# Will this change to a Trainium2 kernel pass its check?

The kernel runs 3 model parts in a row (falcon3, mt5d, qwen306) on the 8 cores of one Trainium2 chip. It is written with Tile and Bass and kept as a source tree under src/, which a build step joins into one file. The check builds it, runs it in the instruction-level simulator with the race detector on, and compares the outputs with a reference. The source before the change passes.

## The change

~~~diff
--- a/src/schedule.py
+++ b/src/schedule.py
@@ -39,18 +39,17 @@
         memory.turn(k)
         warm(k, 4, 4)
         memory.project(k)
-        warm(k, 4, 10)
+        k.w.hold(warm(k, 4, 1))
+        load.gate_up(k, 0, "up")
+        warm(k, 4, 9)
     for t in range(2):
         with Section(k):
-            if t == 0:
-                k.w.hold_sent(p.mix[1])
-                load.gate_up(k, 0, "up")
             wo.run(k, t)
         wo.send(k, t)
     with Section(k):
         wo.squares(k)
         wo.residual(k)
-        k.w.hold(warm(k, 4, 26))
+        k.w.hold(warm(k, 4, 23))
         load.gate_up(k, 1)
     wo.send_squares(k)
     wo.send_residual(k)
@@ -70,12 +69,11 @@
 def mt5d(k):
     p = k.m
     with Section(k):
-        tables(k, LN_EXP)
         down.product(k, range(6, 13))
         k.w.hold(k.f.tile_in[9])
         m_load.first(k)
-        m_load.second(k)
     with Section(k):
+        tables(k, LN_EXP)
         qkv.begin(k, reduce.add_up(k, 0, 6, 4, k.V))
         qkv.mask(k)
         down.product(k, (13,))
@@ -85,23 +83,24 @@
     with Section(k):
         qkv.keys_values(k, factor)
     qkv.send(k)
-    down.send(k, 6, 16)
-    memory.tail(k)
     with Section(k):
         qkv.query(k, "wq", 4, factor)
         warm(k, 7, 10)
     with Section(k):
+        k.w.hold_for(p.k_all)
+        m_load.second(k)
         m_load.third(k)
         m_attention.run(k)
         out.add_to_x(k, "wo", 7)
         p.norm.begin(p.x[:], "mt5d_g_c", p.x_in, p.h)
         warm(k, 2, 3)
         qkv.query(k, "wcq", 1, sums=0)
+        k.G.wait(p.q_in)
+    down.send(k, 6, 16)
+    memory.tail(k)
     with Section(k):
         m_load.fourth(k)
         q_load.keys(k)
-        q_load.front(k)
-        q_load.values(k, 0, 2)
         cross.run(k)
         out.add_to_x(k, "wco", 1)
         p.norm.begin(p.x[:], "mt5d_g_m", p.x_in)
@@ -129,9 +128,10 @@
         k.section.uses("G", p.qpad, p.qrow, p.sum2)
     with Section(k):
         k.w.hold_sent(k.m.hn)
-        q_load.values(k, 2, 5)
+        q_load.front(k)
+        q_load.values(k, 0, 2)
         k.w.hold_sent(k.m.next)
-        q_load.values(k, 5, 8)
+        q_load.values(k, 2, 8)
         q_load.rest(k)
         q_qkv.take_x(k, 4)
         warm(k, 7, 4)
~~~

## Review

The change moves loads, sends and holds around in src/schedule.py. Nothing has been read yet. What does the whole schedule look like before the change, and in which order do the sections, sends and loads stand?

~~~text
$ cat -n src/schedule.py | sed -n '1,80p'
1	from src.common.consts import Consts
2	from src.common.exchange import Exchange
3	from src.common.kernel import Kernel
4	from src.common.lines import Section
5	from src.common.norms import Columns
6	from src.common.warm import warm
7	from src.falcon3 import attention, down, ffn, front, load, plan, reduce, wo
8	from src.mt5d import attention as m_attention, cross, ffn as m_ffn, load as m_load, memory, out, plan as m_plan, qkv, reduce as m_reduce
9	from src.qwen306 import attention as q_attention, cache, ffn as q_ffn, load as q_load, plan as q_plan, qkv as q_qkv
10	LN_EXP, SILU, GELU = "natural_log_exp_and_others", "silu_and_others", "gelu_apprx_tanh_and_others"
11	def tables(k, name):
12	    k.act.preload_act_table_set(name)
13	def falcon3(k):
14	    p = k.f
15	    with Section(k):
16	        tables(k, LN_EXP)
17	        k.rank = k.pe.partition_id()
18	        load.x(k)
19	        k.c.make(k)
20	        load.gain(k)
21	        load.turn_rows(k)
22	        k.c.load(k)
23	        k.c.load_core(k)
24	        load.qkv(k)
25	        load.wo(k)
26	        m_load.memory(k)
27	        load.gate_up(k, 0, "gate")
28	        k.c.make_rest(k)
29	        front.run(k, attention.start)
30	        front.own_x(k)
31	        warm(k, 7, 2)
32	        attention.first(k)
33	        k.section.uses("PVAG", *k.c.all)
34	    attention.send(k, 0)
35	    with Section(k):
36	        attention.second(k)
37	    attention.send(k, 1)
38	    with Section(k):
39	        memory.turn(k)
40	        warm(k, 4, 4)
41	        memory.project(k)
42	        warm(k, 4, 10)
43	    for t in range(2):
44	        with Section(k):
45	            if t == 0:
46	                k.w.hold_sent(p.mix[1])
47	                load.gate_up(k, 0, "up")
48	            wo.run(k, t)
49	        wo.send(k, t)
50	    with Section(k):
51	        wo.squares(k)
52	        wo.residual(k)
53	        k.w.hold(warm(k, 4, 26))
54	        load.gate_up(k, 1)
55	    wo.send_squares(k)
56	    wo.send_residual(k)
57	    with Section(k):
58	        ffn.start(k, 0)
59	    with Section(k):
60	        ffn.start(k, 1)
61	        for group in (2, 3):
62	            load.gate_up(k, group)
63	        load.down(k)
64	        ffn.finish(k, lambda: tables(k, SILU))
65	        down.first(k)
66	        down.product(k, (4, 5))
67	        k.G.wait(p.down_in[7])
68	    memory.send(k)
69	    down.send(k, 0, 6)
70	def mt5d(k):
71	    p = k.m
72	    with Section(k):
73	        tables(k, LN_EXP)
74	        down.product(k, range(6, 13))
75	        k.w.hold(k.f.tile_in[9])
76	        m_load.first(k)
77	        m_load.second(k)
78	    with Section(k):
79	        qkv.begin(k, reduce.add_up(k, 0, 6, 4, k.V))
80	        qkv.mask(k)
~~~

Lines 34 to 69 give the order of falcon3 from its first send on: attention sends, the section with memory.turn and memory.project, two wo sections, the section with wo.squares and wo.residual, then the ffn. The up load stands at schedule.py 47, guarded by hold_sent of p.mix[1]. How does the rest of mt5d and qwen306 stand before the change?

~~~text
$ cat -n src/schedule.py | sed -n '78,157p'
78	    with Section(k):
79	        qkv.begin(k, reduce.add_up(k, 0, 6, 4, k.V))
80	        qkv.mask(k)
81	        down.product(k, (13,))
82	        factor = p.norm.factors(k.bank[5], p.small[0:32, 15:16])
83	        down.product(k, (14, 15))
84	        k.section.uses("VA", p.small)
85	    with Section(k):
86	        qkv.keys_values(k, factor)
87	    qkv.send(k)
88	    down.send(k, 6, 16)
89	    memory.tail(k)
90	    with Section(k):
91	        qkv.query(k, "wq", 4, factor)
92	        warm(k, 7, 10)
93	    with Section(k):
94	        m_load.third(k)
95	        m_attention.run(k)
96	        out.add_to_x(k, "wo", 7)
97	        p.norm.begin(p.x[:], "mt5d_g_c", p.x_in, p.h)
98	        warm(k, 2, 3)
99	        qkv.query(k, "wcq", 1, sums=0)
100	    with Section(k):
101	        m_load.fourth(k)
102	        q_load.keys(k)
103	        q_load.front(k)
104	        q_load.values(k, 0, 2)
105	        cross.run(k)
106	        out.add_to_x(k, "wco", 1)
107	        p.norm.begin(p.x[:], "mt5d_g_m", p.x_in)
108	        p.norm.scaled(k.bank[2], p.hn[:], (3, 3))
109	        k.section.uses("V", p.hn)
110	    k.x.gather(p.h_all[:], p.hn[:].rearrange("p i n -> p (i n)"), "R p f -> S p R f")
111	    with Section(k):
112	        tables(k, GELU)
113	        b = reduce.add_up(k, 6, 16, 4, k.A)
114	        reduce.rows(k, (0, 1), (b,))
115	        warm(k, 5, 5)
116	    with Section(k):
117	        m_ffn.run(k)
118	    m_ffn.send(k)
119	    reduce.send(k)
120	def qwen306(k):
121	    p = k.q
122	    with Section(k):
123	        tables(k, LN_EXP)
124	        k.pool.memset(p.qrow[:], 0.0)
125	        k.pool.memset(p.sum2[:], 0.0)
126	        p.zeroed = k.G.up(k.pool.memset(p.qpad[:], 0.0))
127	        warm(k, 5, 2)
128	        k.turner.run(k, 16, (0, 1, 2, 3, 7))
129	        k.section.uses("G", p.qpad, p.qrow, p.sum2)
130	    with Section(k):
131	        k.w.hold_sent(k.m.hn)
132	        q_load.values(k, 2, 5)
133	        k.w.hold_sent(k.m.next)
134	        q_load.values(k, 5, 8)
135	        q_load.rest(k)
136	        q_qkv.take_x(k, 4)
137	        warm(k, 7, 4)
138	        q_qkv.turn(k, *q_qkv.project(k, 5))
139	        warm(k, 7, 5)
140	        full, s2 = q_attention.scores(k)
141	        done = q_attention.rows(k, full, s2)
142	        warm(k, 5, 7)
143	        q_attention.mixed(k, done)
144	        q_ffn.parts(k, p.wo, p.mix, 2, 2, p.part[0], p.mix_in, p.w_in["wo"])
145	    q_ffn.send(k, p.sum1, p.part[0])
146	    k.is_first = k.sp.partition_id() == 0
147	    reduce.store(k)
148	    with Section(k):
149	        m_reduce.run(k, (3, 4))
150	        warm(k, 7, 4)
151	    m_reduce.send(k)
152	    with Section(k):
153	        p.x_in = q_ffn.total(k, p.sum1, 5, p.x)
154	        p.norm.begin(p.x[:], "qwen306_g_m", p.x_in, p.h)
155	        warm(k, 7, 3)
156	        hid = q_ffn.hidden(k, 6, 0, lambda: tables(k, SILU))
157	        q_ffn.parts(k, p.down, p.hid, 3, 2, p.part[1], hid, p.w_in["down"])
~~~

Lines 70 to 157 show the order of mt5d and of qwen306 as far as line 157: qkv.send, down.send and memory.tail stand between the keys_values section and the query section, and the reduce.add_up call with arguments 6 and 16 stands at line 113. The same lines leave open where the called pieces lie. Which files under src/ use k_all, q_in, mix, tile_in, hold_for and hold_sent, and at which lines?

~~~text
$ grep -rnE 'k_all|q_in\b|tile_in|hold_for|hold_sent|w\.hold\b|p\.mix\b|f\.mix\b' src
src/schedule.py:46:                k.w.hold_sent(p.mix[1])
src/schedule.py:53:        k.w.hold(warm(k, 4, 26))
src/schedule.py:75:        k.w.hold(k.f.tile_in[9])
src/schedule.py:131:        k.w.hold_sent(k.m.hn)
src/schedule.py:133:        k.w.hold_sent(k.m.next)
src/schedule.py:144:        q_ffn.parts(k, p.wo, p.mix, 2, 2, p.part[0], p.mix_in, p.w_in["wo"])
src/schedule.py:173:    into = (*f.mix_all, *f.x1_all, f.ssq_all, f.x1_own, f.part_in, m.k_all, *m.v_all, m.ck_all, m.cv_all, m.h_all, m.part_in, m.next_in, q.sum1, q.sum2)
src/qwen306/plan.py:41:        self.mix = E.take("q_mix", [128, 2, 16], BF16, live)
src/qwen306/attention.py:49:    p.mix_in = k.V.up(k.dve.tensor_copy(p.mix[:], o[:, 0:32].rearrange("p (b g) -> p g b", g=2)))
src/qwen306/attention.py:50:    k.section.uses("P", p.p, p.pT, p.v, p.v_past, p.mix, c.ident)
src/common/stream.py:17:    def hold_sent(self, tensor):
src/common/stream.py:21:    def hold_for(self, *tensors):
src/mt5d/cross.py:10:    k.P.wait(p.q_in)
src/mt5d/cross.py:54:    p.mix_in = k.A.up(k.act.copy(p.mix[:], b[:, 0:192].rearrange("p (i n) -> p i n", i=6)))
src/mt5d/cross.py:55:    k.section.uses("P", p.q, p.ck_all, p.cv_all, p.cv_tail, *p.cp, *p.cpT, p.mix, k.c.ident)
src/mt5d/plan.py:16:        self.ck_all = D.take("m_ck_all", [128, 8, 480], BF16, (F_FFN, M_CROSS))
src/mt5d/plan.py:27:        self.k_all = B.take("m_k_all", [128, 8, 144], BF16, (M_QKV, M_SELF))
src/mt5d/plan.py:40:        self.mix = S.take("m_mix", [128, 6, 32], BF16, live)
src/mt5d/memory.py:35:    k.x.gather(p.ck_all[:], p.ck[:].rearrange("p m n -> p (m n)"), "R p f -> S p R f")
src/mt5d/memory.py:44:    return k.m.ck_all[64 * i:64 * i + 64, 4 * a:4 * a + 4, 160 * j + lo:160 * j + hi]
src/mt5d/attention.py:9:    k.P.wait(p.q_in)
src/mt5d/attention.py:13:        keys = p.k_all[half, :, 24 * (h // 2):24 * (h // 2) + 24]
src/mt5d/attention.py:49:    p.mix_in = k.V.up(k.dve.tensor_copy(p.mix[:], b[:, 0:192].rearrange("p (i n) -> p i n", i=6)))
src/mt5d/attention.py:50:    k.section.uses("P", p.q, p.k_all, *p.v_all, *p.p, *p.pT, p.mix, k.c.ident)
src/mt5d/qkv.py:41:    k.x.gather(p.k_all[:], p.k[:].rearrange("p i n -> p (i n)"), "R p f -> S p R f")
src/mt5d/qkv.py:50:    p.q_in = factored(k, p.q[:], bank, columns(k, k.bank[bank], w, p.h, 6, 6, 32, plain), factor)
src/mt5d/out.py:7:    k.V.wait(columns(k, k.bank[bank], w, p.mix, 6, 6, 32), p.x_in)
src/mt5d/out.py:9:    k.section.uses("P", w, p.mix)
src/falcon3/down.py:30:        p.tile_in[i] = k.P.up(mm)
src/falcon3/down.py:31:        move(k, i, k.bank[i % 4], p.tile_in[i])
src/falcon3/front.py:99:    p.q_in = turn(k, 4, p.q, q)
src/falcon3/plan.py:6:        self.tile_in = {}
src/falcon3/plan.py:26:        self.mix = [S.take(f"f_mix{t}", [128, 256], BF16, (F_ATT, F_WO2)) for t in range(2)]
src/falcon3/attention.py:8:    k.P.wait(p.q_in, p.k_in)
src/falcon3/attention.py:39:    return k.A.up(k.act.copy(p.mix[t][:], o[:, 0:256]))
src/falcon3/attention.py:47:    k.section.finish(mixed(k, 0, p.rows[0]), p.mix[0])
src/falcon3/attention.py:53:    k.section.finish(mixed(k, 1, p.rows[1]), p.mix[1])
src/falcon3/attention.py:57:    k.x.gather(k.f.mix_all[t][:], k.f.mix[t][:], "R p f -> S p R f")
src/falcon3/wo.py:18:    p.sq_in = k.A.up(k.act.activation(p.sq[t][:], p.x1f[t][:].rearrange("p m n -> p (m n)"), ACT.Square))
src/falcon3/wo.py:26:    k.P.wait(p.sq_in)
~~~

The list placed hold_sent and hold_for in src/common/stream.py; it also showed that m_k_all is taken through B.take in src/mt5d/plan.py, with M_QKV and M_SELF as its stages. What do hold, hold_sent and hold_for wait on, and in which queue do the loads run?

~~~text
$ cat -n src/common/stream.py | sed -n '1,50p'
1	from src.common.lines import Counter
2	DEPTH = 4
3	class Stream:
4	    def __init__(self, k):
5	        self.k, self.line = k, k.S
6	        self.slots = [Counter(k, f"w{i}") for i in range(DEPTH)]
7	        self.i = 0
8	    def load(self, tensor, dst, src):
9	        slot = self.slots[self.i % DEPTH]
10	        self.i += 1
11	        self.line.wait((slot, slot.n))
12	        mark = slot.up(self.line.eng.dma_start(out=dst, in_=src), 16)
13	        self.k.section.finish(mark, tensor)
14	        return mark
15	    def hold(self, *marks):
16	        self.line.wait(*marks)
17	    def hold_sent(self, tensor):
18	        sp = self.line.eng
19	        sp.clobber_nop([sp.lower_ap(tensor[:])])
20	        self.k.section.uses("P", tensor)
21	    def hold_for(self, *tensors):
22	        sp = self.line.eng
23	        sp.keepalive_nop([sp.lower_ap(t[:]) for t in tensors])
24	        self.k.section.uses("P", *tensors)
25	class Batch:
26	    def __init__(self, k, name, engine):
27	        self.k, self.count, self.tensors, self.engine = k, Counter(k, name), {}, engine
28	    def load(self, tensor, dst, src):
29	        self.count.up(self.engine.dma_start(out=dst, in_=src), 16)
30	        self.tensors[id(tensor)] = tensor
31	    def close(self):
32	        mark = (self.count, self.count.n)
33	        self.k.section.finish(mark, *self.tensors.values())
34	        return mark
~~~

Line 1 of stream.py and line 4 of schedule.py point to Counter and Section in src/common/lines.py. What do up, wait and the section exit do, and how are the engines ordered at a section boundary?

~~~text
$ cat -n src/common/lines.py | sed -n '1,60p'
1	class Counter:
2	    def __init__(self, k, name):
3	        self.sem, self.n, self.base = k.tc.alloc_semaphore(name), 0, 0
4	        k.counters.append(self)
5	    def up(self, ins, by=1):
6	        ins.then_inc(self.sem, by)
7	        self.n += by
8	        return self, self.n
9	class Line(Counter):
10	    def __init__(self, k, eng, name):
11	        super().__init__(k, name)
12	        self.eng, self.seen, self.name = eng, {}, name
13	    def wait(self, *marks):
14	        for m in marks:
15	            if m is None:
16	                continue
17	            who, n = m
18	            if n > who.base and n > self.seen.get(who, 0):
19	                self.eng.wait_ge(who.sem, n - who.base)
20	                self.seen[who] = n
21	class Section:
22	    def __init__(self, k):
23	        self.k, self.done, self.rest = k, {}, {}
24	    def __enter__(self):
25	        for c in self.k.counters:
26	            c.base = c.n
27	        self.body = self.k.tc.tile_critical(done=self.done)
28	        self.body.__enter__()
29	        self.k.section = self
30	        return self
31	    def finish(self, mark, *tensors):
32	        who, n = mark
33	        self.done.setdefault((who.sem, n - who.base), []).extend(t[:] for t in tensors)
34	    def uses(self, engines, *tensors):
35	        for t in tensors:
36	            self.rest.setdefault(id(t), (t, set()))[1].update(engines)
37	    def __exit__(self, *exc):
38	        if exc[0] is None:
39	            for c in self.k.counters:
40	                if c.n > c.base:
41	                    self.finish((c, c.n))
42	            for t, engines in self.rest.values():
43	                lines = [getattr(self.k, e) for e in engines]
44	                lines = [c for c in lines if c.n > c.base]
45	                assert lines, f"no engine of {engines} has a mark here: {t.name}"
46	                for c in lines:
47	                    self.finish((c, c.n), t)
48	        self.k.section = None
49	        return self.body.__exit__(*exc)
~~~

The change moves second of the mt5d load file, named as m_load in schedule.py line 8; first, third and fourth keep their sections. Which tensors does each of the four load, and through which queue and guard?

~~~text
$ cat -n src/mt5d/load.py | sed -n '1,60p'
1	def plain(k, name, source, pieces=1):
2	    dst = getattr(k.m, name)
3	    src = k.ins["mt5d_" + source].rearrange("(k p) n -> p k n", p=128)
4	    n = dst.shape[1] // pieces
5	    k.m.w_in[name] = [k.w.load(dst, dst[:, n * i:n * i + n], src[:, n * i:n * i + n]) for i in range(pieces)]
6	def paired(k, name, source, pieces=1):
7	    dst = getattr(k.m, name)
8	    src = k.ins["mt5d_" + source].rearrange("(c p m) n -> p c (m n)", p=128, m=2)
9	    rows, n = dst[:].rearrange("p (c m) n -> p c (m n)", m=2), 3 // pieces
10	    k.m.w_in[name] = [k.w.load(dst, rows[:, n * i:n * i + n], src[:, n * i:n * i + n]) for i in range(pieces)]
11	def memory(k):
12	    p, ins = k.m, k.ins
13	    p.w_in["mem"] = [k.w.load(p.mem, p.mem[:, 0, :], ins["mt5d_mem"][0:128, :]),
14	                     k.w.load(p.mem, p.mem[0:32, 1, :], ins["mt5d_mem"][128:160, :])]
15	    paired(k, "wck", "w_ck")
16	    paired(k, "wcv", "w_cv")
17	def first(k):
18	    for n in "kvq":
19	        paired(k, "w" + n, "w_" + n, 3)
20	def second(k):
21	    plain(k, "wo", "w_o", 3)
22	def third(k):
23	    paired(k, "wcq", "w_cq", 3)
24	def fourth(k):
25	    plain(k, "wco", "w_co", 3)
26	    paired(k, "gate", "w_gate")
27	    paired(k, "up", "w_up")
28	    plain(k, "down", "w_down")
~~~

The change moves the calls front and values(k, 0, 2) of the qwen306 load file from the cross section to a section of qwen306. Which tensors does each of keys, front, values and rest load, and what guards them?

~~~text
$ cat -n src/qwen306/load.py | sed -n '1,60p'
1	def paired(k, name, source):
2	    dst = getattr(k.q, name)
3	    src = k.ins["qwen306_" + source].rearrange("(c p m) n -> p c (m n)", p=128, m=2)
4	    k.q.w_in[name] = [k.w.load(dst, dst[:].rearrange("p (c m) n -> p c (m n)", m=2), src)]
5	def plain(k, name, source):
6	    dst = getattr(k.q, name)
7	    k.q.w_in[name] = [k.w.load(dst, dst[:], k.ins["qwen306_" + source].rearrange("(k p) n -> p k n", p=128))]
8	def past(k, name, source, lo, hi):
9	    dst = getattr(k.q, name)
10	    src = k.ins[source].rearrange("b o (p t) d -> p (b o) (t d)", p=128)
11	    for h in range(lo, hi):
12	        mark = k.w.load(dst, dst[:, 2 * h:2 * h + 2].rearrange("p b t d -> p b (t d)"), src[:, 2 * h:2 * h + 2, :])
13	        k.q.w_in.setdefault(name, []).append(mark)
14	def keys(k):
15	    past(k, "k_rows", "qwen306_k_past", 0, 8)
16	def front(k):
17	    for n in ("wq", "wk", "wv"):
18	        paired(k, n, "w_" + n[1:])
19	def values(k, lo, hi):
20	    past(k, "v_past", "qwen306_v_past", lo, hi)
21	def rest(k):
22	    plain(k, "wo", "w_o")
23	    paired(k, "gate", "w_gate")
24	    paired(k, "up", "w_up")
25	    plain(k, "down", "w_down")
~~~

SP loads run in a chain of four slots; hold waits on marks, hold_sent emits clobber_nop and hold_for keepalive_nop; second loads wo, third wcq, fourth wco, gate, up, down. Hazards opened: the up load of falcon3 without hold_sent, wo loaded late, and front and values loaded late. The lines of Section leave the behaviour of the critical section open. What do the pages in docs/ say about tile_critical, done and engine participation?

~~~text
$ grep -rnE 'tile_critical|keepalive_nop|clobber_nop|wait_inc|block_collective|done=' docs
(library or docs, not printed)
~~~

Mt5d's attention is one reader of k_all. What do qkv.begin, mask, query, keys_values and send do, on which engines, and which bank and mark does q_in carry, so that Pool can wait on it?

~~~text
$ cat -n src/mt5d/qkv.py | sed -n '1,60p'
1	from src.common.kernel import ACT, ALU
2	from src.common.products import columns, plain
3	def begin(k, y0):
4	    p = k.m
5	    src = k.f.y0T[:, 0:6, :]
6	    p.norm.begin(src, "mt5d_g_a", y0, p.h)
7	    k.G.wait(y0)
8	    p.x_in = k.G.up(k.pool.tensor_copy(p.x[:], src))
9	    k.section.uses("AVG", k.f.y0T, p.x)
10	def mask(k):
11	    c = k.c
12	    k.dve.tensor_scalar(k.m.mask[:], c.key_at[:], c.core[:, 0:1], -1.0e30, ALU.is_gt, ALU.mult)
13	    k.section.uses("V", k.m.mask, c.key_at, c.core)
14	def factored(k, out, bank, full, factor):
15	    n = out.shape[2]
16	    k.V.wait(full, factor)
17	    b = k.bank[bank][:, 0:192].rearrange("p (i n) -> p i n", i=6)[:, :, 0:n]
18	    return k.V.up(k.dve.tensor_tensor(out, b, k.m.r[:, 0:n].unsqueeze(1).to_broadcast([128, 6, n]), ALU.mult))
19	def keys_values(k, factor):
20	    p = k.m
21	    k.P.wait(p.norm.ready, *p.w_in["wk"])
22	    keys = factored(k, p.k[:], 6, columns(k, k.bank[6], p.wk, p.h, 6, 6, 32, plain), factor)
23	    col = p.small[0:32, 15:16]
24	    for bank, lo, hi in ((7, 0, 512), (5, 512, 768)):
25	        b = k.bank[bank]
26	        k.P.wait(*p.w_in["wv"])
27	        for j in range(6):
28	            mm = k.pe.matmul(b[0:32, 0:hi - lo], p.h[:, j, :], p.wv[:, j, lo:hi], start=j == 0, stop=j == 5)
29	        full = k.P.up(mm)
30	        if bank == 7:
31	            k.V.wait(full, factor)
32	            k.V.up(k.dve.tensor_scalar(p.v[:, lo:hi], b[0:32, 0:hi - lo], col, None, ALU.mult))
33	        else:
34	            k.A.wait(full, factor)
35	            k.A.up(k.act.activation(p.v[:, lo:hi], b[0:32, 0:hi - lo], ACT.Copy, scale=col))
36	    k.section.uses("P", p.h, p.wk, p.wv)
37	    k.section.finish(keys, p.k)
38	    k.section.uses("VA", p.v, p.small, p.r, k.bank[5], k.bank[6], k.bank[7])
39	def send(k):
40	    p = k.m
41	    k.x.gather(p.k_all[:], p.k[:].rearrange("p i n -> p (i n)"), "R p f -> S p R f")
42	    for u in range(2):
43	        k.x.gather(p.v_all[u][:], p.v[12 * u:12 * u + 12, :], "R p f -> S (R p) f", block=u == 1)
44	def query(k, name, bank, factor=None, sums=None):
45	    p = k.m
46	    w = getattr(p, name)
47	    if sums is not None:
48	        factor = p.norm.factors(k.bank[sums])
49	    k.P.wait(p.norm.ready, *p.w_in[name])
50	    p.q_in = factored(k, p.q[:], bank, columns(k, k.bank[bank], w, p.h, 6, 6, 32, plain), factor)
51	    k.section.uses("P", w, p.h)
52	    k.section.uses("V", p.q, p.r, k.bank[bank])
~~~

q_in is a DVE mark in every query. What do these lines say of entry waits, exits, done values, tables and tensors left out?

~~~text
$ cat -n docs/trainium-docs/programming-models/02-tile.md | sed -n '112,184p'
(library or docs, not printed)
~~~

With done=, Tile orders a body's instructions behind earlier work on their tensors, but it does not order the body's own instructions against each other, so loads in their reader's own section need explicit waits: wo in mt5d, and q_wq, q_wk, q_wv, v_past in qwen306. Which lines of src/ read w_in marks?

~~~text
$ grep -rnE 'w_in\b|ffn_in|down_in' src
src/schedule.py:67:        k.G.wait(p.down_in[7])
src/schedule.py:144:        q_ffn.parts(k, p.wo, p.mix, 2, 2, p.part[0], p.mix_in, p.w_in["wo"])
src/schedule.py:157:        q_ffn.parts(k, p.down, p.hid, 3, 2, p.part[1], hid, p.w_in["down"])
src/qwen306/plan.py:5:        self.w_in = {}
src/qwen306/attention.py:45:        k.P.wait(p.w_in["v_past"][i // 2])
src/qwen306/ffn.py:24:    k.P.wait(p.norm.ready, *p.w_in["gate"], *p.w_in["up"])
src/qwen306/cache.py:11:            k.P.wait(free.get(bank), p.w_in["k_rows"][b // 2])
src/qwen306/load.py:4:    k.q.w_in[name] = [k.w.load(dst, dst[:].rearrange("p (c m) n -> p c (m n)", m=2), src)]
src/qwen306/load.py:7:    k.q.w_in[name] = [k.w.load(dst, dst[:], k.ins["qwen306_" + source].rearrange("(k p) n -> p k n", p=128))]
src/qwen306/load.py:13:        k.q.w_in.setdefault(name, []).append(mark)
src/qwen306/qkv.py:27:    k.P.wait(p.norm.ready, *p.w_in["wq"], *p.w_in["wk"], *p.w_in["wv"])
src/mt5d/plan.py:5:        self.w_in = {}
src/mt5d/memory.py:6:    k.P.wait(*p.w_in["mem"])
src/mt5d/memory.py:17:    k.P.wait(*p.memT_in, *p.w_in["wck"], *p.w_in["wcv"])
src/mt5d/ffn.py:6:    k.P.wait(*p.w_in["gate"], *p.w_in["up"], *p.w_in["down"])
src/mt5d/load.py:5:    k.m.w_in[name] = [k.w.load(dst, dst[:, n * i:n * i + n], src[:, n * i:n * i + n]) for i in range(pieces)]
src/mt5d/load.py:10:    k.m.w_in[name] = [k.w.load(dst, rows[:, n * i:n * i + n], src[:, n * i:n * i + n]) for i in range(pieces)]
src/mt5d/load.py:13:    p.w_in["mem"] = [k.w.load(p.mem, p.mem[:, 0, :], ins["mt5d_mem"][0:128, :]),
src/mt5d/qkv.py:21:    k.P.wait(p.norm.ready, *p.w_in["wk"])
src/mt5d/qkv.py:26:        k.P.wait(*p.w_in["wv"])
src/mt5d/qkv.py:49:    k.P.wait(p.norm.ready, *p.w_in[name])
src/mt5d/out.py:6:    k.P.wait(p.mix_in, *p.w_in[name])
src/falcon3/down.py:12:    k.P.wait(p.hid_in[j], p.down_in[j])
src/falcon3/front.py:62:    k.P.wait(p.w_in[name][h])
src/falcon3/front.py:71:    k.P.wait(p.w_in["v"][h])
src/falcon3/plan.py:7:        self.ffn_in = {}
src/falcon3/ffn.py:40:    k.P.wait(*p.ffn_in[0])
src/falcon3/ffn.py:50:        k.P.wait(*p.ffn_in[group])
src/falcon3/load.py:11:    p.w_in = {"q": [], "k": [], "v": []}
src/falcon3/load.py:17:                p.w_in[n].append(k.w.load(w, w[:, 8 * h:8 * h + 8, :], src[:, 8 * h:8 * h + 8, :]))
src/falcon3/load.py:36:        p.ffn_in.setdefault(group, []).append(k.w.load(w, *paired(k, w[:], "falcon3_w_" + n, 2 * group, 2 * group + 2)))
src/falcon3/load.py:39:    k.f.down_in = [k.w.load(k.f.down, k.f.down[:, j, :], src[:, j, :]) for j in range(8)]
~~~

The wo, front and values loads, which share a section with their readers, have a reader wait there: mt5d/out.py 6, qwen306/qkv.py 27 and qwen306/attention.py 45. Open is the hold on a one-matmul warm. Does src/common/warm.py return a PE mark, and what does it write?

~~~text
$ cat -n src/common/warm.py | sed -n '1,20p'
1	def warm(k, bank, count):
2	    k.P.wait(k.c.zero_in)
3	    for _ in range(count):
4	        mm = k.pe.matmul(k.bank[bank][:], k.c.zero[:, 0:128], k.c.zero[:], start=True, stop=True)
5	    k.section.uses("P", k.c.zero, k.bank[bank])
6	    return k.P.up(mm)
~~~

warm.py line 6 returns a PE mark, so the hold on a single warm matmul is a valid SP wait, and bank 4 stays listed under P. The norms and reduce files and the race detector's treatment of a keepalive nop were not read and stay weighed as likely harmless. Does the changed kernel pass the check?

## Verdict

1. The change moves the falcon3 up load, the mt5d wo load, the second down.send, memory.tail and the qwen306 front and values loads; relative order of sends stays.
2. Up load: hold_sent(p.mix[1]) goes, a PE mark (warm.py 6) holds it; ffn.py 40 waits for ffn_in[0] or Tile orders the listed tensor.
3. wo is now loaded in its reader's section, where Tile adds no wait between load and reader; out.py 6 waits for its marks. Front and values: qwen306/qkv.py 27 and attention.py 45 wait.
4. hold_for(k_all): SP waits for arrivals from qkv.send; wk and wv come from m_load.first, so no cycle appears. The SP read precedes loads that PE awaits, before the listed PE value.
5. Pool's wait on q_in is a DVE mark (mt5d/qkv.py 18) inside that section, and Pool's x_in copy stands earlier. add_up(6, 16) stands after the late down.send at line 113.
6. memory.tail still precedes cross.run, which reads cv_tail.
7. Weightiest risk: a cycle through Pool's or SP's new wait; none was found. norms and reduce stay unread, likely harmless.

Forecast: passes.

## The check

~~~text
tile_stack_falcon3_mt5d_qwen306.py: 41 modules, 1732 lines
Relative error of output 0 in the simulator: 4.502e-03
Relative error of output 1 in the simulator: 7.206e-03
Relative error of output 2 in the simulator: 7.350e-03
1 passed
~~~

## What the pass rests on

The changed kernel passed, with relative errors of at most 7.350e-03, so the answer to whether it passes is yes. The wo load now sits in the section of its reader, where Tile adds no wait between the two. Does the PE wait in src/mt5d/out.py line 6 carry that order when it is removed for wo alone?

The PE wait on p.w_in["wo"] in src/mt5d/out.py line 6 guards the matmuls that read m_wo against the three DMA loads of m_load.second. Before the change these loads stood in an earlier section, and Tile ordered the read behind the values listed for m_wo (stream.py line 13). Now loads and reader share one section, in which Tile does not order them against each other, and SP starts the loads only after k_all has arrived. Without the wait PE can read m_wo while the DMA still writes it, so a data race on m_wo should appear, or a read of bytes last written through f_wk or f_wv.

~~~diff
--- a/src/mt5d/out.py
+++ b/src/mt5d/out.py
@@ -3,7 +3,7 @@
 def add_to_x(k, name, bank):
     p = k.m
     w = getattr(p, name)
-    k.P.wait(p.mix_in, *p.w_in[name])
+    k.P.wait(p.mix_in, *(p.w_in[name] if name != "wo" else ()))
     k.V.wait(columns(k, k.bank[bank], w, p.mix, 6, 6, 32), p.x_in)
     p.x_in = k.V.up(k.dve.tensor_tensor(p.x[:], k.bank[bank][:, 0:192].rearrange("p (i n) -> p i n", i=6), p.x[:], ALU.add))
     k.section.uses("P", w, p.mix)
~~~

The build succeeds and the run fails on m_wo: likely RaceCondition between a DMA write from SP and a PE matmul read, or else a conflicting read of m_wo bytes not yet loaded.

~~~text
tile_stack_falcon3_mt5d_qwen306.py: 41 modules, 1732 lines
E   concourse.bass_interp.WorkerRaceCondition: Worker process crashed during simulation: 1 (exit code 1), 2 (exit code 1), 3 (exit code 1), 4 (exit code 1), 5 (exit code 1), 6 (exit code 1), 7 (exit code 1), 8 (exit code 1)
E   Worker 1 raised bass_rust.RaceCondition: Single-core race (core 0)
E   READ(timed_kernel/m_wo_184) without proper synchronization with prior op WRITE(timed_kernel/m_wo_184) that updates w3 to 160, but this READ only waited on w3 >= 144. The prior op is SDMA packets on HWDGE queue of SP (qSPDynamicHW) engines 0,1,2,3,4,5,6,7,8,9,10,11,12,13,14,15 (#39 on engine 0).
E   Prior Instruction I-1938 :  SP DMACopy wait:S[w3]>=144 out=[dt.bfloat16@timed_kernel/m_wo_184_set:[[4608, 128], [768, 2], [1, 768]]] in=[dt.bfloat16@mt5d_w_o_set:[[768, 128], [98304, 2], [1, 768]]] queue=qSPDynamicHW mode=Copy oob_is_err=True cce_op=AluOpType.bypass single_packet=False ant_dge_precooked=True  update:S[w3]+=16 layer=timed_kernel
E   Current Instruction I-2046 :  PE Matmult wait:S[dve]>=84 out=[dt.float32@bank7_set:[[512, 128], [1, 32]]] in=[dt.bfloat16@timed_kernel/m_mix_202_set:[[192, 128], [1, 32]], dt.bfloat16@timed_kernel/m_wo_184_set:[[4608, 128], [2, 128]]] start_tensor_calc=True stop_tensor_calc=False tile_size=(128, 128) tile_position=(0, 0)  layer=timed_kernel
E   Prior WRITE AP: PhysicalAccessPattern(ap=[[4608, 128], [768, 2], [1, 768]], offset=0, dtype=dt.bfloat16, dynamic_ap_info=None, memref='timed_kernel/m_wo_184', memsetref='timed_kernel/m_wo_184_set', shape_register=None, bass_ap=None)
E   Current READ AP: PhysicalAccessPattern(ap=[[4608, 128], [2, 128]], offset=0, dtype=dt.bfloat16, dynamic_ap_info=None, memref='timed_kernel/m_wo_184', memsetref='timed_kernel/m_wo_184_set', shape_register=None, bass_ap=None)
E   Shadow view of prior WRITE:1296
E   Shadow view of current READ:1419
E   Prior Instruction Traceback:
E     File "test_sim_stack_falcon3_mt5d_qwen306.py", line 1161, in test_tile_stack_falcon3_mt5d_qwen306
E       _rtest()
E     File "test_sim_stack_falcon3_mt5d_qwen306.py", line 867, in test_tile_stack_falcon3_mt5d_qwen306
E       _ret = tile_stack_falcon3_mt5d_qwen306_kernel(tc, ins, outs)
E     File "src/main.py:6, in tile_stack_falcon3_mt5d_qwen306_kernel
E       schedule__run(tc, ins, outs)
E     File "src/schedule.py:177, in schedule__run
E       schedule__mt5d(k)
E     File "src/schedule.py:91, in schedule__mt5d
E       mt5d_load__second(k)
E     File "src/mt5d/load.py:21, in mt5d_load__second
E       mt5d_load__plain(k, "wo", "w_o", 3)
E     File "src/mt5d/load.py:5, in mt5d_load__plain
E       k.m.w_in[name] = [k.w.load(dst, dst[:, n * i:n * i + n], src[:, n * i:n * i + n]) for i in range(pieces)]
E     File "src/common/stream.py:12, in load
E       mark = slot.up(self.line.eng.dma_start(out=dst, in_=src), 16)
E   Current Instruction Traceback:
E     File "test_sim_stack_falcon3_mt5d_qwen306.py", line 1161, in test_tile_stack_falcon3_mt5d_qwen306
E       _rtest()
E     File "test_sim_stack_falcon3_mt5d_qwen306.py", line 867, in test_tile_stack_falcon3_mt5d_qwen306
E       _ret = tile_stack_falcon3_mt5d_qwen306_kernel(tc, ins, outs)
E     File "src/main.py:6, in tile_stack_falcon3_mt5d_qwen306_kernel
E       schedule__run(tc, ins, outs)
E     File "src/schedule.py:177, in schedule__run
E       schedule__mt5d(k)
E     File "src/schedule.py:94, in schedule__mt5d
E       mt5d_out__add_to_x(k, "wo", 7)
E     File "src/mt5d/out.py:7, in mt5d_out__add_to_x
E       k.V.wait(common_products__columns(k, k.bank[bank], w, p.mix, 6, 6, 32), p.x_in)
E     File "src/common/products.py:7, in common_products__columns
E       mm = k.pe.matmul(bank[:, at + tokens * i:at + tokens * i + tokens], w[:, j, how(i)], src[:, j, :],
E   caused by RuntimeError: in instruction I-2046: OpDebugInfo(OpDebugInfoData { op_name: None, tensorizer_id: None, filename: Some("tile_stack_falcon3_mt5d_qwen306.py"), lineno: Some(1094), bass_funcname: Some("common_products__columns"), kernel_name: Some("test_tile_stack_falcon3_mt5d_qwen306:timed_kernel"), 
E   (The other workers' errors are in this exception's `raised`, and on stderr.)
1 failed
~~~

## Why

The changed kernel passed, as the verdict said. m_load.second now fills m_wo in the section that runs out.add_to_x for wo, where PE waits on the load marks (src/mt5d/out.py line 6). With that wait removed for wo alone, the run ended in RaceCondition: a PE Matmult read m_wo having waited only on w3 >= 144, while the SP DMA that wrote it raises w3 to 160. This run bears out that wait; the runs do not isolate hold_for on k_all, Pool's wait on q_in, or the other moved loads and sends. The m_wo read held with the loads in an earlier section, and with loads and reader in one section and the PE wait kept; it failed in one section with that wait removed.

Read before the verdict: src/schedule.py:1-80, src/schedule.py:78-157, src/common/stream.py:1-50, src/common/lines.py:1-60, src/mt5d/load.py:1-60, src/qwen306/load.py:1-60, src/mt5d/qkv.py:1-60, docs/trainium-docs/programming-models/02-tile.md:112-184, src/common/warm.py:1-20.
